# Will this change to a Trainium2 kernel pass its check?

The kernel runs 3 model parts in a row (retnet, hunyuan, clip) on the 8 cores of one Trainium2 chip. It is written with Tile and Bass and kept as a source tree under src/, which a build step joins into one file. The check builds it, runs it in the instruction-level simulator with the race detector on, and compares the outputs with a reference. The source before the change passes.

## The change

~~~diff
--- a/src/common/memory.py
+++ b/src/common/memory.py
@@ -136,7 +136,7 @@
 hunyuan.co     0 1 7
 hunyuan.mean   3
 hunyuan.var    4
-hunyuan.gate   5
+hunyuan.gate   6
 hunyuan.bup    7
 hunyuan.up     0 1 2 3 4 5
 hunyuan.x2     6 7
--- a/src/hunyuan/config.py
+++ b/src/hunyuan/config.py
@@ -20,16 +20,17 @@
     }
 ORDER_QKV = """
 qk0 apply2 apply3 norm1 turn2 mo4 rs4 qkv2 apply4 qk1 mo5 rs5 norm2 qkv3 apply5 turn4 qk2 norm3
-qkv4 norm4 own qkv5 qk3 norm5 max1 qk4 qk5 modo
+qkv4 norm4 own qkv50 qk3 qkv51 norm5 max1 qk4 qk5 modo
 """
+QKV_CUT = 6
 ORDER_HEADS = """
 S00 S01 S02 warm3 R0 S10 S11 S12 E00 R1 M200 E01 M210 M201 E02 M211 M202 E10 M212 E11 V00 R2 M300 E12 V01 M310 M301
 E20 M311 V02 M302 E21 M312 V10 V11 R3 E22 V12 X0 E30 V20 E31 V21 E32 V22 V30 V31 V32 X1
 """
-ORDER_OUTPUT = "text kv0 kn0 kv1 kn1 vecs gateo base warm2 mix0 warm5 mix1 gain share open o0 o4 o8"
+ORDER_OUTPUT = "text kv0 kn0 kv1 kn1 vecs gain share gateo base warm4 mix0 warm2 mix1 open o0 o4 o8"
 ORDER_CROSS = """
-cq0 bco cq1 cn0 cs0 cq2 cn1 cs1 cq3 cn2 ct0 late cs2 cv0 cn3 ct1 cs3 cv1 ct2 modx land warm2 tx0 cv2 ct3
-co0 cv3 tx5 co5 tx8 warm1 co8
+cq0 bco cq1 cn0 cs0 cq2 cn1 cs1 cq3 cn2 ct0 late cs2 cv0 cn3 ct1 cs3 modx cv1 ct2 land warm2 tx0 cv2 ct3
+co0 cv3 tx5 co5 tx8 warm1 modf co8
 """
 PARTS = {0: 5, 5: 8, 8: KT}
 
--- a/src/hunyuan/ffn.py
+++ b/src/hunyuan/ffn.py
@@ -9,15 +9,17 @@
     L.s3 = L.keep("s3", [P, KT, 2], BF)
     two_parts(L, L.s3, L.modT[:, KT:2 * KT])
 @scoped
-def prepare_up(L):
-    nc, s3 = L.nc, L.s3
-    bps, L.bup = L.bank("bup", [P, HT, 2]), L.keep("bup", [P, HT])
+def shift_up(L):
+    L.bup_ps = L.bank("bup", [P, HT, 2])
     for kt in range(KT):
-        w = L.wup.row(kt)
-        products(L, [(bps[:, ht, :], w[:, 128 * ht:128 * ht + 128], s3[:, kt, :], ht == 0 and kt == 0, kt == KT - 1)
+        products(L, [(L.bup_ps[:, ht, :], L.wup.row(kt)[:, 128 * ht:128 * ht + 128], L.s3[:, kt, :], ht == 0 and kt == 0, kt == KT - 1)
                      for ht in range(HT)])
+@scoped
+def scale_up(L):
+    nc, L.bup = L.nc, L.keep("bup", [P, HT])
+    for kt in range(KT):
         nc.vector.tensor_scalar(L.wup.row(kt), L.wup.row(kt), L.modT[:, 2 * KT + kt:2 * KT + kt + 1], None, ALU.mult)
-    nc.vector.tensor_reduce(L.bup[:], bps[:], AXX, ALU.add)
+    nc.vector.tensor_reduce(L.bup[:], L.bup_ps[:], AXX, ALU.add)
     nc.vector.tensor_tensor(L.bup[:], L.bup[:], L.vec["b_up"], ALU.add)
 GATE_TILES = 3
 def own_features(L, engine):
--- a/src/hunyuan/layer.py
+++ b/src/hunyuan/layer.py
@@ -11,8 +11,8 @@
     centre, co_part, cq_group, cq_norm, cross_scores, cross_turn, cross_values, deviation, squares, turn_mix2,
 )
 from src.hunyuan.ffn import (
-    DOWN_COLS, down_empty, down_finish, down_matmul, down_sum, own_gate, prepare_up, residual_rows, split_gate, split_shift,
-    up_first, up_second,
+    DOWN_COLS, down_empty, down_finish, down_matmul, down_sum, own_gate, residual_rows, scale_up, shift_up, split_gate,
+    split_shift, up_first, up_second,
 )
 from src.hunyuan.loads import (
     EARLY, bias_rows, head_rows, plan_cond, plan_down, plan_late_vectors, plan_o, plan_square, plan_text, plan_up, plan_wmod,
@@ -98,7 +98,7 @@
     "open": loads_go_on, "o": o_group,
     "cq": cq_group, "bco": output_bias, "cn": cq_norm, "cs": cross_scores, "ct": cross_turn, "late": lambda L: L.stream.later("w_up", plan_up(L), L.Vall),
     "cv": cross_values, "tx": turn_mix2, "co": co_part,
-    "modx": lambda L: modulate(L, L.wm345, COLS[0:KT], L.heads_block, L.m345, "mod345"), "land": land,
+    "modx": lambda L: modulate(L, L.wm345, COLS[0:KT], L.heads_block, L.m345, "mod345"), "land": land, "modf": ffn_modulation,
 }
 def take_rows(L, handover, y):
     L.y, L.before = y, handover
@@ -119,7 +119,7 @@
     L.wcq, L.wco = square(L, {"w_cq": 4, "w_cq_late": 2}), square(L, {"w_co": 6})
     plan_cq, plan_co = plan_square(L, L.wcq, "w_cq", cut=2), plan_square(L, L.wco, "w_co")
     L.wm345, plan_m345 = plan_wmod(L, "w_mod345", 33 * 128, 33 * 128, pieces=3)
-    L.stream.prefetch("cross", [plan_o(L, slice(EARLY, None)), plan_cq, plan_co[:3], L.gate, plan_m345, plan_co[3:]])
+    L.stream.prefetch("cross", [plan_o(L, slice(EARLY, None)), plan_cq, L.gate, plan_co[:3], plan_m345, plan_co[3:]])
 def output(L):
     residual_tiles(L)
     run(L, ORDER_OUTPUT, STEPS)
@@ -133,17 +133,16 @@
     for i, (k0, k1) in enumerate(((0, 3), (3, KT))):
         block.share(L.cAll[0][:, :, k0:k1, :], L.cT[:, 0, k0:k1, :], f"first{i}")
     squares(L)
+    shift_up(L)
     deviation(L)
     block.share(L.rall[:], L.rstd[:], "rstd")
     block.share(L.cAll[1][:], L.cT[:, 1, :, :], "second")
     L.stream.later("w_down", plan_down(L), L.rall)
     L.nc.scalar.preload_act_table(ACTF.Gelu_apprx_tanh)
     ffn_tiles(L)
-    ffn_modulation(L)
-    prepare_up(L)
-    own_gate(L)
+    scale_up(L)
 def up(L):
-    up_first(L, lambda: residual_rows(L))
+    up_first(L, lambda: (own_gate(L), residual_rows(L)))
     L.recv = [L.take("recv", "recv", [P, 8, SL], BF) for _ in range(NT)]
     for ht in range(HT):
         up_second(L, ht)
--- a/src/hunyuan/qkv.py
+++ b/src/hunyuan/qkv.py
@@ -4,7 +4,7 @@
 from src.common.products import product, turn
 from src.common.tiles import spread
 from src.hunyuan.attention import early_max
-from src.hunyuan.config import D, E, KT, NT, SL
+from src.hunyuan.config import D, E, KT, NT, QKV_CUT, SL
 @scoped
 def ln_moments(L, tt):
     st = L.st[tt] = L.lnst.next()
@@ -32,14 +32,15 @@
             scale, shift = L.mod01[:, KT + kt:KT + kt + 1], L.mod01[:, kt:kt + 1]
             affine(L, act, L.hT[:, kt, 128 * tt:128 * (tt + 2)], tpv[:, kk, :], scale, shift)
 @scoped
-def qkv_matmul(L, tt):
-    qk, vv = L.bank("qk", [P, 2, SL]), L.bank("v", [P, SL])
-    for kt in range(KT):
+def qkv_matmul(L, tt, half=None):
+    if not half:
+        L.acc[tt] = L.bank("qk", [P, 2, SL]), L.bank("v", [P, SL])
+    qk, vv = L.acc[tt]
+    for kt in {None: range(KT), 0: range(0, QKV_CUT), 1: range(QKV_CUT, KT)}[half]:
         lhs, ends = L.hT[:, kt, 128 * tt:128 * tt + 128], kt == KT - 1
         for i in range(2):
             product(L, qk[:, i, :], [(lhs, L.wqkv[i][:, kt, :])], opens=i == 0 and kt == 0, closes=ends, shared=True)
-        product(L, vv[:], [(lhs, L.wqkv[2][:, kt, :])], opens=kt == 0, closes=ends)
-    L.acc[tt] = qk, vv
+        product(L, vv[:], [(lhs, L.wqkv[2][:, kt, :])], opens=kt == 0, closes=ends, shared=half is not None)
 @scoped
 def qkv_norm(L, tt):
     add = L.nc.vector.tensor_tensor
--- a/src/hunyuan/text.py
+++ b/src/hunyuan/text.py
@@ -21,11 +21,11 @@
     z = L.ztext.next()
     bias = L.bckv[:].rearrange("p (a e) -> p a e", e=E)
     L.nc.vector.tensor_tensor(z[:], kv[:].rearrange("p a (h e) -> p (a h) e", e=E), bias, ALU.add)
-    L.nc.gpsimd.tensor_copy(L.vc[:, i, :, 0:E], z[:, 2:4, :])
+    L.nc.vector.tensor_copy(L.vc[:, i, :, 0:E], z[:, 2:4, :])
     L.kz[i] = z
 @scoped
 def text_norm(L, i):
-    L.kn[i] = rms_heads(L, L.kz[i][:, 0:2, :], L.zntext.next()[:, 0:2, :])
+    L.kn[i] = rms_heads(L, L.kz[i][:, 0:2, :], L.zntext.next()[:, 0:2, :], L.nc.vector)
 @scoped
 def text_gain(L):
     tq = L.bank("textk", [P, 2, 2, 128], BF)
--- a/src/schedule.py
+++ b/src/schedule.py
@@ -6,7 +6,7 @@
 from src.retnet import layer as retnet
 BETWEEN = """
 r:x3 h:w0 h:begin0 h:small0 h:sq0 r:D0 r:X5 r:x2 r:x4 r:x5 r:n2 r:U2 h:index h:cond0 r:D1 h:mod0 r:F0 r:t2 r:n3 r:U3
-h:mod1 h:wo0 r:D2 h:mod2 r:F1 r:t3 r:n4 h:mod3 h:mo0 r:U4 h:store0 h:heads0 h:early0 h:bias0 r:D3 h:gains0 r:F2 r:t4 r:n5 h:mo1 r:U5
+h:mod1 h:wo0 r:D2 h:mod2 r:F1 r:t3 r:n4 h:mod3 h:mo0 r:U4 h:store0 h:heads0 h:early0 h:bias0 r:D3 h:gains0 r:t4 r:F2 r:n5 h:mo1 r:U5
 """
 LAST = """
 h:store1 h:tables0 h:rs0 h:rs1 r:D4 h:apply0 h:apply1 r:t5 h:finish0 r:D5 r:F3 h:turn0 r:F4 h:mo2 h:rs2
~~~

## Review

The diff moves hunyuan.gate from bank 5 to bank 6 in src/common/memory.py and keeps the bup bank open across deviation and ffn_tiles. Which other bank names share banks 5, 6 and 7 in the table around that hunk, and how does the file turn a name into a bank?

~~~text
$ cat -n src/common/memory.py | sed -n '84,163p'
84	139232  19456  clip.softmax          clip.start        clip.layers
85	160096  15360  clip.yall             hunyuan.up        clip.layers
86	175456 1536   clip.heads_a          hunyuan.down      clip.layers
87	211680 1152   clip.vown_a           hunyuan.down      clip.layers
88	176992 7040   clip.heads            clip.start        clip.layers
89	184032  3200   clip.x                clip.start        clip.layers
90	187232  6400   clip.hid              clip.start        clip.layers
91	193888  5120   clip.koth             hunyuan.down      clip.layers
92	199520  7680   clip.y                clip.start        clip.layers
93	207200  4480   clip.norm2            clip.start        clip.layers
94	"""
95	BANKS = """
96	retnet.v       0 7 6 0 0 0
97	retnet.g       5 4 3 2 2 6
98	retnet.qk      2 1 2 6 1 3
99	retnet.pre     0 5
100	retnet.st      2 7 1 7 5 7 2 4
101	retnet.mix     0 4 5 3 4 1
102	retnet.mixT    5 3 4 6 6 0
103	retnet.o       1 7 5 7 6 7
104	retnet.x1      5 3 2 3 2 7
105	retnet.u       4 5
106	retnet.hidT    1 6 6 6 6 6
107	retnet.d       0 1 2 3
108	retnet.sum     7
109	
110	hunyuan.cond   7
111	hunyuan.mod    7 7 3
112	hunyuan.bqkv   6
113	hunyuan.heads  7
114	hunyuan.vec    6
115	hunyuan.turn   0 1 2
116	hunyuan.qk     3 4
117	hunyuan.v      5 6
118	hunyuan.turnqk 7
119	hunyuan.max    0 1 2 3 4 5 0 1 2 0 1 5
120	hunyuan.half   0 1
121	hunyuan.exp    2 4
122	hunyuan.row    7
123	hunyuan.pv     6
124	hunyuan.text   0 1
125	hunyuan.kv     4 5
126	hunyuan.textk  6
127	hunyuan.xown   1 2
128	hunyuan.mix    3
129	hunyuan.o      0 1 2
130	hunyuan.cq     0 1
131	hunyuan.cqn    2
132	hunyuan.cs     3 4 7 3 0 1 4 7
133	hunyuan.cturn  5
134	hunyuan.cpv    6
135	hunyuan.mix2   2
136	hunyuan.co     0 1 7
137	hunyuan.mean   3
138	hunyuan.var    4
139	hunyuan.gate   5
140	hunyuan.bup    7
141	hunyuan.up     0 1 2 3 4 5
142	hunyuan.x2     6 7
143	hunyuan.warm   6 7 6 6 6 6
144	
145	clip.mm        0 1 2
146	clip.s         3 4
147	clip.t         6 7 5
148	"""
149	AREAS = {name: (int(lo), int(size), STAGES.index(a), STAGES.index(b))
150	         for lo, size, name, a, b in (line.split() for line in PLAN.splitlines() if line)}
151	TURNS = {kind: [int(b) for b in banks] for kind, *banks in (line.split() for line in BANKS.splitlines() if line)}
152	def check():
153	    for name, (lo, size, a, b) in AREAS.items():
154	        assert 0 <= lo and lo + size <= END and lo % 32 == 0 and a <= b, name
155	        for other, (lo2, size2, a2, b2) in AREAS.items():
156	            apart = lo + size <= lo2 or lo2 + size2 <= lo or b < a2 or b2 < a
157	            assert other == name or apart, (name, other)
158	    assert all(0 <= b < 8 for banks in TURNS.values() for b in banks)
~~~

The table, from before the change, gives bank 5 to hunyuan.gate (the diff makes it 6), bank 6 to x2, warm and cpv among others, and bank 7 to bup, x2, cs and co among others; the conversion from name to list is TURNS at line 151. Hazards to settle: bup and x2 sharing bank 7, gate and x2 sharing bank 6, s3 read by shift_up before it exists, modf's bank, the split qkv group, queue order. What do ffn.py's functions take and write?

~~~text
$ cat -n src/hunyuan/ffn.py | sed -n '1,80p'
1	import concourse.bass as bass
2	from src.common.names import ACTF, ALU, AXX, BF, P
3	from src.common.order import scoped
4	from src.common.products import product, products, summed, turn
5	from src.common.tiles import rows, spread
6	from src.hunyuan.config import D, HALF, HT, KT, OWN, SL
7	from src.hunyuan.mod import two_parts
8	def split_shift(L):
9	    L.s3 = L.keep("s3", [P, KT, 2], BF)
10	    two_parts(L, L.s3, L.modT[:, KT:2 * KT])
11	@scoped
12	def prepare_up(L):
13	    nc, s3 = L.nc, L.s3
14	    bps, L.bup = L.bank("bup", [P, HT, 2]), L.keep("bup", [P, HT])
15	    for kt in range(KT):
16	        w = L.wup.row(kt)
17	        products(L, [(bps[:, ht, :], w[:, 128 * ht:128 * ht + 128], s3[:, kt, :], ht == 0 and kt == 0, kt == KT - 1)
18	                     for ht in range(HT)])
19	        nc.vector.tensor_scalar(L.wup.row(kt), L.wup.row(kt), L.modT[:, 2 * KT + kt:2 * KT + kt + 1], None, ALU.mult)
20	    nc.vector.tensor_reduce(L.bup[:], bps[:], AXX, ALU.add)
21	    nc.vector.tensor_tensor(L.bup[:], L.bup[:], L.vec["b_up"], ALU.add)
22	GATE_TILES = 3
23	def own_features(L, engine):
24	    core = L.m.index(engine)
25	    return core * KT // 8 - core // 7, (core * KT % 8) * (SL // KT) + core // 7 * 128
26	def split_gate(L):
27	    L.m5 = L.keep("m5", [P, GATE_TILES, 2], BF)
28	    first, _ = own_features(L, L.nc.vector)
29	    two_parts(L, L.m5, L.modT[:, bass.ds(first + 3 * KT, GATE_TILES)])
30	@scoped
31	def own_gate(L):
32	    ps = L.bank("gate", [P, 4, 128])
33	    for i in range(GATE_TILES):
34	        product(L, ps[:, i, :], [(L.m5[:, i, j:j + 1].to_broadcast([P, 128]), L.ident[:]) for j in range(2)])
35	    _, at = own_features(L, L.nc.scalar)
36	    L.nc.scalar.copy(L.gsl[:], rows(ps[:])[:, bass.ds(at, SL)])
37	@scoped
38	def residual_rows(L):
39	    gb = L.keep("gb5", [P, KT])
40	    L.nc.vector.tensor_tensor(gb[:], L.modT[:, 3 * KT:4 * KT], L.vec["b_down"], ALU.mult)
41	    xb = L.take("xb", "xb", [P, KT, OWN], BF)
42	    L.nc.vector.tensor_tensor(xb[:], L.x2T[:], spread(gb[:], OWN), ALU.add)
43	    for m0, m1 in ((0, 6), (6, KT)):
44	        tp = L.bank("x2", [P, 8, 128], BF)
45	        turn(L, [(tp[0:OWN, m - m0, :], xb[:, m, :]) for m in range(m0, m1)])
46	        L.nc.scalar.copy(L.x2rows[:, 128 * m0:128 * m1], rows(tp[0:OWN, 0:m1 - m0, :]))
47	    L.cross_block.send(L.x2tok[:], L.x2rows[:], "x2tok", rearrange="R (t j) (S n) -> S (R j) t n", sizes={"j": 16, "n": SL})
48	def _up_term(L, hf, ht, kt):
49	    return L.wup.row(kt)[:, 128 * ht:128 * ht + 128], L.cAll[hf][:, :, kt, :]
50	def _up_finish(L, up, hf, ht):
51	    u = L.u3.next()
52	    L.nc.vector.tensor_tensor(u[:], up[:], L.rall[:, :, HALF * hf:HALF * hf + HALF], ALU.mult)
53	    dst = L.hid[:, ht, 3 * hf:3 * hf + 3, :].rearrange("p i (r j) -> p r i j", r=8)
54	    L.nc.scalar.activation(dst, u[:].rearrange("p r (i j) -> p r i j", j=16), ACTF.Gelu_apprx_tanh, bias=L.bup[:, ht:ht + 1])
55	@scoped
56	def up_first(L, meanwhile):
57	    ups = [L.bank("up", [P, 8, HALF]) for _ in range(HT)]
58	    for kt in range(KT):
59	        for ht in range(HT):
60	            product(L, ups[ht][:], [_up_term(L, 0, ht, kt)], opens=kt == 0, closes=kt == KT - 1)
61	    meanwhile()
62	    for ht in range(HT):
63	        _up_finish(L, ups[ht], 0, ht)
64	@scoped
65	def up_second(L, ht):
66	    _up_finish(L, summed(L, "up", [P, 8, HALF], [_up_term(L, 1, ht, kt) for kt in range(KT)]), 1, ht)
67	DOWN_COLS = slice(0, 512), slice(512, 1024), slice(1024, D)
68	@scoped
69	def down_matmul(L, host, tt, cols):
70	    n, d = cols.stop - cols.start, host.bank("mm", [P, 512])
71	    product(L, d[:, 0:n], [(L.hid[:, ht, tt, :], L.wdn.row(ht)[:, cols]) for ht in range(HT)])
72	    return d
73	@scoped
74	def down_empty(L, tt, d, part, cols):
75	    L.nc.scalar.copy(part[:, cols], d[:, 0:cols.stop - cols.start])
76	    if cols is DOWN_COLS[-1]:
77	        L.down_block.send(L.recv[tt][:], part[:], f"recv{tt}", rearrange="R p (S n) -> S p R n", sizes={"n": SL})
78	@scoped
79	def down_sum(L, host, tt):
80	    return summed(host, "t", [P, SL], [(L.ident[:], L.recv[tt][:, c, :]) for c in range(8)])
~~~

In ffn.py the x2 bank is opened in residual_rows at line 44, after up_first's first-half products, and own_gate opens the gate bank at line 32. Both run in the meanwhile call at line 61 under the diff, and gsl is written on the scalar engine. In what order does layer.py run ffn, ffn_tiles, ffn_modulation and the stages, and what do these lines say of the L.bank helper?

~~~text
$ cat -n src/hunyuan/layer.py | sed -n '76,154p'
76	    L.heads_block.all_sent("sent_keys", 1, [L.kc])
77	    L.stream.open_gate(L.gate, L.kc, L.nc.gpsimd)
78	    L.heads_block.all_sent("sent_values", 1, [L.vc])
79	def ffn_modulation(L):
80	    finish_mod(L, L.m345[:], 1, 4)
81	    split_gate(L)
82	    split_shift(L)
83	def land(L):
84	    own_tiles(L)
85	    L.cross_block = open_block(L, [*L.cAll, L.rall, L.x2tok], "first0 first1 second rstd x2tok")
86	STEPS = {
87	    "w": first_weights, "small": small_loads, "wo": second_weights, "sq": first_square, "store": store_early, "begin": begin, "heads": lambda L, _: head_tiles(L), "tables": begin_norm, "cond": lambda L, _: silu_cond(L),
88	    "early": lambda L, _: turn_early_vectors(L), "bias": lambda L, _: spread_qkv_bias(L),
89	    "gains": lambda L, _: turn_head_vectors(L),
90	    "mod": modulate_first,
91	    "finish": finish_first, "mo": ln_moments, "rs": ln_rstd, "apply": ln_apply,
92	    "turn": turn_tiles, "qkv": qkv_matmul, "norm": qkv_norm, "own": share_own_rows, "index": read_index,
93	    "modo": lambda L: modulate(L, L.wm2, COLS[0:KT], L.heads_block, L.m2, "mod2"), "qk": qk_turn, "max": early_max,
94	    "E": exp_scores, "V": weigh_values, "M": maxima, "S": last_max, "R": max_row, "X": send_mix,
95	    "warm": lambda L, n: L.warm(n), "text": text_turn,
96	    "kv": text_kv, "kn": text_norm, "vecs": turn_vectors, "gateo": lambda L: finish_mod(L, L.m2[:], 0, 1),
97	    "base": residual_base, "mix": turn_mix, "gain": text_gain, "share": text_share,
98	    "open": loads_go_on, "o": o_group,
99	    "cq": cq_group, "bco": output_bias, "cn": cq_norm, "cs": cross_scores, "ct": cross_turn, "late": lambda L: L.stream.later("w_up", plan_up(L), L.Vall),
100	    "cv": cross_values, "tx": turn_mix2, "co": co_part,
101	    "modx": lambda L: modulate(L, L.wm345, COLS[0:KT], L.heads_block, L.m345, "mod345"), "land": land,
102	}
103	def take_rows(L, handover, y):
104	    L.y, L.before = y, handover
105	def project(L):
106	    attention_tiles(L)
107	    exchanged_tiles(L)
108	    L.heads_block = open_block(
109	        L, [L.m2, L.m345, L.xown, L.Kall, L.Vall, *L.mixg], "mod2 mod345 xown keys values mix0 mix1 sent_keys sent_values")
110	    L.stream.hold([L.before.landed[NT - 1]])
111	    for tt in range(2, NT):
112	        L.before.store(tt)
113	    L.stream.prefetch("text", [plan_text(L), plan_late_vectors(L)])
114	    text_tiles(L)
115	    run(L, ORDER_QKV, STEPS)
116	def attention(L):
117	    run(L, ORDER_HEADS, STEPS)
118	    L.gate = L.stream.gate("keys_sent")
119	    L.wcq, L.wco = square(L, {"w_cq": 4, "w_cq_late": 2}), square(L, {"w_co": 6})
120	    plan_cq, plan_co = plan_square(L, L.wcq, "w_cq", cut=2), plan_square(L, L.wco, "w_co")
121	    L.wm345, plan_m345 = plan_wmod(L, "w_mod345", 33 * 128, 33 * 128, pieces=3)
122	    L.stream.prefetch("cross", [plan_o(L, slice(EARLY, None)), plan_cq, plan_co[:3], L.gate, plan_m345, plan_co[3:]])
123	def output(L):
124	    residual_tiles(L)
125	    run(L, ORDER_OUTPUT, STEPS)
126	def cross(L):
127	    L.x2T = L.xpT
128	    cross_tiles(L)
129	    run(L, ORDER_CROSS, STEPS)
130	def second_norm(L):
131	    block = L.cross_block
132	    centre(L)
133	    for i, (k0, k1) in enumerate(((0, 3), (3, KT))):
134	        block.share(L.cAll[0][:, :, k0:k1, :], L.cT[:, 0, k0:k1, :], f"first{i}")
135	    squares(L)
136	    deviation(L)
137	    block.share(L.rall[:], L.rstd[:], "rstd")
138	    block.share(L.cAll[1][:], L.cT[:, 1, :, :], "second")
139	    L.stream.later("w_down", plan_down(L), L.rall)
140	    L.nc.scalar.preload_act_table(ACTF.Gelu_apprx_tanh)
141	    ffn_tiles(L)
142	    ffn_modulation(L)
143	    prepare_up(L)
144	    own_gate(L)
145	def up(L):
146	    up_first(L, lambda: residual_rows(L))
147	    L.recv = [L.take("recv", "recv", [P, 8, SL], BF) for _ in range(NT)]
148	    for ht in range(HT):
149	        up_second(L, ht)
150	    L.handover = Handover(L, "handover.second", NT, SL)
151	    L.down_block = L.handover.open([f"{n}{tt}" for n in ("recv", "rows") for tt in range(NT)], also=L.recv)
152	SPARE = NT - 1
153	def down(L, host):
154	    for tt in range(NT):
~~~

The diff leaves the bup tile open past the end of the scoped shift_up function and likewise the qk and v tiles past the first half of qkv_matmul. Where are scoped, bank and TURNS defined, and where do s3, gsl, split_shift, split_gate, ffn_modulation and ffn_tiles stand in src/?

~~~text
$ grep -rnE 'def (scoped|bank|modulate|ffn_modulation|ffn_tiles|product|products|rms_heads|warm|land|run|loads_go_on|two_parts|squares|deviation|keep|take)\b|TURNS|split_shift|split_gate|\bgsl\b|L\.m5\b|"mod345"|modT\b|ORDER_|L\.gate\b|"warm' src
src/retnet/config.py:28:ORDER_START = """
src/retnet/config.py:34:ORDER_EMPTY = "V0 G0 V1 G1 V2 G2"
src/retnet/config.py:35:ORDER_ATTN = """
src/retnet/config.py:42:ORDER_LAST_MIX = "pv5 ln5 o2 gate5 r2 T5"
src/retnet/config.py:43:ORDER_FFN = "O3 n0 X2 U0 X3 O4 t0 n1 U1 X4 O5 t1"
src/retnet/layer.py:5:from src.retnet.config import CW, EARLY, NB, NJ, ORDER_ATTN, ORDER_EMPTY, ORDER_FFN, ORDER_LAST_MIX
src/retnet/layer.py:37:    run(L, ORDER_EMPTY, STEPS)
src/retnet/layer.py:43:    run(L, ORDER_ATTN, STEPS)
src/retnet/layer.py:45:    run(L, ORDER_LAST_MIX, STEPS)
src/retnet/layer.py:55:    run(L, ORDER_FFN, STEPS)
src/retnet/start.py:8:    CW, DV, FIRST, GR, GRANULES, LATER, LATER_W, NB, NJ, ORDER_START, WARM, XPARTS,
src/retnet/start.py:114:        for word in ORDER_START.split():
src/retnet/plan.py:74:def ffn_tiles(L):
src/hunyuan/cross.py:82:def squares(L):
src/hunyuan/cross.py:85:def deviation(L):
src/hunyuan/config.py:21:ORDER_QKV = """
src/hunyuan/config.py:25:ORDER_HEADS = """
src/hunyuan/config.py:29:ORDER_OUTPUT = "text kv0 kn0 kv1 kn1 vecs gateo base warm2 mix0 warm5 mix1 gain share open o0 o4 o8"
src/hunyuan/config.py:30:ORDER_CROSS = """
src/hunyuan/output.py:12:    L.nc.vector.tensor_tensor(L.gb[:], L.modT[:, 0:KT], L.vec["b_o"], ALU.mult)
src/hunyuan/output.py:31:    nc.vector.tensor_tensor(u[:, 0:n, :], acc[:, 0:n, :], spread(L.modT[:, g:g + n], OWN), ALU.mult)
src/hunyuan/layer.py:9:from src.hunyuan.config import D, HT, KT, NT, ORDER_CROSS, ORDER_HEADS, ORDER_OUTPUT, ORDER_QKV, OWN, SL
src/hunyuan/layer.py:14:    DOWN_COLS, down_empty, down_finish, down_matmul, down_sum, own_gate, prepare_up, residual_rows, split_gate, split_shift,
src/hunyuan/layer.py:56:def modulate(L, pieces, cols, block, every, name):
src/hunyuan/layer.py:72:    mod_finish(L, every, L.modT[:, a * KT:b * KT], L.vec["b_mod"][:, a * KT:b * KT])
src/hunyuan/layer.py:75:def loads_go_on(L):
src/hunyuan/layer.py:77:    L.stream.open_gate(L.gate, L.kc, L.nc.gpsimd)
src/hunyuan/layer.py:79:def ffn_modulation(L):
src/hunyuan/layer.py:81:    split_gate(L)
src/hunyuan/layer.py:82:    split_shift(L)
src/hunyuan/layer.py:83:def land(L):
src/hunyuan/layer.py:95:    "warm": lambda L, n: L.warm(n), "text": text_turn,
src/hunyuan/layer.py:101:    "modx": lambda L: modulate(L, L.wm345, COLS[0:KT], L.heads_block, L.m345, "mod345"), "land": land,
src/hunyuan/layer.py:115:    run(L, ORDER_QKV, STEPS)
src/hunyuan/layer.py:117:    run(L, ORDER_HEADS, STEPS)
src/hunyuan/layer.py:118:    L.gate = L.stream.gate("keys_sent")
src/hunyuan/layer.py:122:    L.stream.prefetch("cross", [plan_o(L, slice(EARLY, None)), plan_cq, plan_co[:3], L.gate, plan_m345, plan_co[3:]])
src/hunyuan/layer.py:125:    run(L, ORDER_OUTPUT, STEPS)
src/hunyuan/layer.py:129:    run(L, ORDER_CROSS, STEPS)
src/hunyuan/plan.py:13:    def keep(self, name, shape, dtype=F32):
(75 lines in all)
~~~

layer.py shows ffn_modulation followed by split_gate and split_shift at lines 79 to 82, ffn_tiles after deviation at 141, and the gate opened by loads_go_on at 77; bank and scoped were not shown. The match at plan.py:13 points to the tile helpers. What do keep, bank, warm and ffn_tiles in hunyuan/plan.py do, and in which areas do m5, s3, gsl and modT lie?

~~~text
$ cat -n src/hunyuan/plan.py | sed -n '1,80p'
1	from src.common.arena import Tenant
2	from src.common.machine import Layer
3	from src.common.names import BF, F32, P
4	from src.common.products import keep_warm
5	from src.common.tiles import filled
6	from src.hunyuan.config import D, E, EPS, H, HALF, HT, KT, M_TXT, NT, OWN, SL, T
7	PER_TILE = "st xn acc qn kn kz wqkv squared weights turned"
8	class Hunyuan(Layer):
9	    def __init__(self, m, ins, out):
10	        super().__init__(m, Tenant(m.arena, "hunyuan"), ins, out)
11	        for name in PER_TILE.split():
12	            setattr(self, name, {})
13	    def keep(self, name, shape, dtype=F32):
14	        return self.take("keep", name, shape, dtype)
15	    def warm(self, n):
16	        keep_warm(self, self.bank("warm", [P, 512]), self.ones, n)
17	def modulation_tiles(L):
18	    L.m01, L.m2, L.m345 = (L.keep(f"mall{n}", [P, 8, n]) for n in (22, 11, 33))
19	def constants(L):
20	    L.ones = filled(L.nc.vector, L.keep("ones", [P, 512], BF), 1.0)
21	    L.eps = filled(L.nc.vector, L.keep("eps", [P, 1]), EPS)
22	    L.modT, L.gsl = L.keep("modT", [P, 66]), L.keep("gsl", [P, SL])
23	def head_tiles(L):
24	    nc = L.nc
25	    L.qT, L.kT = (L.take("qkv", n, [P, 2, T], BF) for n in ("qT", "kT"))
26	    L.V = L.take("qkv", "V", [P, NT, 2, E + 1], BF)
27	    nc.gpsimd.memset(L.qT[64:128, :, :], 0.0)
28	    nc.gpsimd.memset(L.kT[64:128, :, :], 0.0)
29	    nc.gpsimd.memset(L.kT[96:97, :, :], 1.0)
30	    nc.gpsimd.memset(L.V[:, :, :, E:E + 1], 1.0)
31	def exchanged_tiles(L):
32	    take, ring = (lambda *how: L.take("heads", *how)), (lambda *how: L.mem.ring("heads", *how))
33	    L.Kall = take("Kall", [P, 8, 2, M_TXT], BF)
34	    L.Vall = take("Vall", [P, 8, 2, 2, E + 1], BF)
35	    L.mixg = [take(f"mixg{hf}", [HALF, 8, SL], BF) for hf in range(2)]
36	    L.ztext, L.zntext = ring("ztext", [P, 4, E], F32, 2), ring("zntext", [P, 4, E], BF, 2)
37	    L.xown = take("xown", [OWN, 8, *L.before.slot], L.before.dtype)
38	    L.u = ring("u", [P, 4, OWN], F32, 2)
39	def norm_tiles(L):
40	    L.xh = L.mem.ring("norm", "xh", [P, D], BF, 4)
41	    L.lnst = L.mem.ring("keep", "lnst", [P, 3], F32, 4)
42	    L.triples = filled(L.nc.vector, L.keep("triples", [P, 6 * -(-KT // 2) * 2]), P // 2)
43	def qkv_tiles(L):
44	    L.hT = L.take("hT", "hT", [P, KT, T], BF)
45	    L.z, L.zn = L.mem.ring("z", "z", [P, 4, E], F32, 3), L.mem.ring("z", "zn", [P, 4, E], BF, 4)
46	    L.sq, L.ss = L.mem.ring("keep", "sq", [P, E], BF, 2), L.mem.ring("keep", "ss", [P, 4], F32, 4)
47	def attention_tiles(L):
48	    ring = L.mem.ring
49	    L.pt, L.mix = ring("scores", "pt", [P, NT, 384], BF, 3), ring("scores", "mix", [P, 3, SL], BF, 2)
50	    L.neg, L.negb = ring("keep", "neg", [P, 3, 2], F32, 4), ring("keep", "negb", [P, 3], BF, 4)
51	    L.rec = ring("keep", "rec", [P, 3], F32, 2)
52	    L.units = [{"id": (hf, h), "neg": L.neg.next()} for hf in range(2) for h in range(2)]
53	    for hf in range(2):
54	        L.units[2 * hf]["mix"] = L.units[2 * hf + 1]["mix"] = L.mix.next()
55	def residual_tiles(L):
56	    L.xpT, L.x1T = (L.take("residual", n, [P, KT, OWN]) for n in ("xpT", "x1T"))
57	    L.x1b, L.mixT = (L.take(n, n, [P, KT, OWN], BF) for n in ("x1b", "mixT"))
58	def cross_tiles(L):
59	    L.qc = L.take("own", "qc", [E, H, OWN], BF)
60	    take, ring = (lambda *how: L.take("cross", *how)), (lambda *how: L.mem.ring("cross", *how))
61	    L.p, L.cpt = ring("p", [OWN, 4, M_TXT], BF, 2), ring("cpt", [P, 8, OWN], BF, 2)
62	    L.mix2, L.mix2T = take("mix2", [OWN, H, E], BF), take("mix2T", [P, KT, OWN], BF)
63	    L.q2 = ring("q2", [E, 4, OWN], BF, 2)
64	    L.x2b, L.csq = take("x2b", [P, KT, OWN], BF), take("csq", [P, 2, KT, HALF], BF)
65	    L.cneg, L.crec = (L.mem.ring("keep", n, [OWN, 4], F32, 2) for n in ("cneg", "crec"))
66	    L.rq = L.keep("rq", [OWN, H])
67	def own_tiles(L):
68	    L.rstd = L.take("rstd", "rstd", [P, OWN])
69	    L.cT = L.take("own", "cT", [P, 2, KT, HALF], BF)
70	    L.x2rows = L.take("own", "x2rows", [OWN, D], BF)
71	    L.rall = L.take("own", "rall", [P, 8, OWN])
72	    L.x2tok = L.take("x2tok", "x2tok", [P, NT, SL], BF)
73	    L.cAll = [L.take("gathered", "cAll", [P, 8, KT, HALF], BF) for _ in range(2)]
74	def ffn_tiles(L):
75	    ring = L.mem.ring
76	    L.hid = L.take("hid", "hid", [P, HT, NT, P], BF)
77	    L.part, L.u3 = ring("part", "part", [P, D], BF, 3), ring("up", "u3", [P, 8, HALF], F32, 3)
78	    L.gated, L.o = ring("down", "gated", [P, SL], F32, 2), ring("o", "o", [P, SL], BF, NT)
~~~

hunyuan/plan.py shows ffn_tiles taking hid, part, u3, gated and o and opening no bank, and modT as one [P, 66] keep tile; bank itself was not there, and warm passes through it at line 16. Where in src/common are bank, scoped, keep_warm, shared, closes and the release of a tile defined?

~~~text
$ grep -rnE 'def |release|TURNS|shared|scope|priority|class ' src/common/order.py
2:def run(L, order, steps):
6:def weave(order, layers):
11:def chain(*steps):
12:    def all_of_them(L, *digits):
16:def scoped(fn):
17:    def step(L, *args, **kw):
19:        with L.nc.named_scope(tag):
22:def after(m, later, earlier, reason="loads go between the exchanges"):
24:def beside(m, later, earlier, reason="other quadrants of the PSUM bank"):
26:def seen_by(engine, tiles):
~~~

Same origin: the call to bank in warm and the shared keyword in qkv_matmul. Which lines of src/common define bank, the two product helpers, rings, and the stream gate?

~~~text
$ grep -rnE 'def (bank|product|products|summed|keep_warm|turn|gate|open_gate|prefetch|later|hold|take|ring|next|run|scoped|share|send|all_sent)\b|TURNS|shared' src/common
src/common/products.py:1:def product(m, out, terms, opens=True, closes=True, shared=False):
src/common/products.py:5:            out, lhs, rhs, start=opens and i == 0, stop=closes and i == len(terms) - 1, skip_group_check=shared)
src/common/products.py:7:def summed(L, kind, shape, terms):
src/common/products.py:11:def products(m, sums):
src/common/products.py:14:def turn(m, pairs):
src/common/products.py:25:def keep_warm(m, ps, const, n):
src/common/handover.py:18:    def send(self, b, src, name):
src/common/handover.py:36:    def all_sent(self):
src/common/arena.py:1:from src.common.memory import AREAS, END, TURNS, check
src/common/arena.py:14:        self.serial, self.turns = 0, dict.fromkeys(TURNS, 0)
src/common/arena.py:21:    def bank(self, kind, shape, dtype):
src/common/arena.py:24:        bank, name = TURNS[kind][turn % len(TURNS[kind])], kind.replace(".", "_")
src/common/arena.py:33:    def take(self, name, shape, dtype):
src/common/arena.py:36:    def ring(self, name, shape, dtype, n):
src/common/arena.py:43:    def next(self, shape=None):
src/common/arena.py:54:    def take(self, area, name, shape, dtype=F32):
src/common/arena.py:58:    def ring(self, area, name, shape, dtype, n):
src/common/arena.py:60:    def bank(self, kind, shape, dtype=F32):
src/common/stream.py:45:    def prefetch(self, name, plan):
src/common/stream.py:57:    def later(self, name, loads, arrived):
src/common/stream.py:61:    def hold(self, tiles):
src/common/stream.py:63:    def gate(self, name):
src/common/stream.py:65:    def open_gate(self, gate, tile, engine):
src/common/order.py:2:def run(L, order, steps):
src/common/order.py:16:def scoped(fn):
src/common/vectors.py:12:    def turn(self, kind, area="keep", dtype=F32):
src/common/memory.py:151:TURNS = {kind: [int(b) for b in banks] for kind, *banks in (line.split() for line in BANKS.splitlines() if line)}
src/common/memory.py:158:    assert all(0 <= b < 8 for banks in TURNS.values() for b in banks)
src/common/exchange.py:13:            replica_groups=CHIP, sems=len(names) if self.opened else RING, shared_outs=[t[:] for t in landing], **how))
src/common/exchange.py:22:    def share(self, dst, src, name, **how):
src/common/exchange.py:24:    def send(self, dst, src, name, sent=None, alone=False, **how):
src/common/exchange.py:29:    def all_sent(self, sent, n, sources):
src/common/arms.py:37:    def send(self, kind, build, mask, sources, landing, increments, receivers=range(CORES)):
src/common/planner.py:22:    def run(self, start, cost):
src/common/planner.py:38:    def later(self, cost, emit):
src/common/planner.py:121:    def take(self, cost):
src/common/planner.py:182:    def later(self, cost, emit):
src/common/planner.py:194:    def run(self, strands, dry):
~~~

The grep places bank at arena.py:21 and 60, with take at 33 and 54, and order.py shows scoped only entering a named scope. How does bank pick and free a bank, so that the bup tile held from shift_up to scale_up and the qkv halves stay valid, and how does take wait for an older tile on the same bytes?

~~~text
$ cat -n src/common/arena.py | sed -n '1,64p'
1	from src.common.memory import AREAS, END, TURNS, check
2	from src.common.names import BF, F32, U16
3	BANK = 2048
4	def width(shape, dtype):
5	    size = 2 if dtype in (BF, U16) else 4
6	    for n in shape[1:]:
7	        size *= n
8	    return -(-size // 32) * 32
9	class Arena:
10	    def __init__(self, tc, stack):
11	        check()
12	        self.sbuf = stack.enter_context(tc.sbuf_pool(name="arena", bufs=1))
13	        self.psum = stack.enter_context(tc.psum_pool(name="banks", bufs=1))
14	        self.serial, self.turns = 0, dict.fromkeys(TURNS, 0)
15	    def area(self, name):
16	        return Area(self, name, *AREAS[name][:2])
17	    def place(self, name, shape, dtype, offset):
18	        self.serial += 1
19	        assert offset + width(shape, dtype) <= END, name
20	        return self.sbuf.tile(shape, dtype, name=f"{name}_{self.serial}", offset=offset)
21	    def bank(self, kind, shape, dtype):
22	        self.serial += 1
23	        turn, self.turns[kind] = self.turns[kind], self.turns[kind] + 1
24	        bank, name = TURNS[kind][turn % len(TURNS[kind])], kind.replace(".", "_")
25	        return self.psum.tile(shape, dtype, name=f"{name}_{self.serial}", offset=BANK * bank)
26	class Area:
27	    def __init__(self, arena, name, start, size):
28	        self.arena, self.name, self.start, self.size = arena, name, start, size
29	        self.taken = 0
30	    def at(self, name, shape, dtype, offset=0):
31	        assert offset + width(shape, dtype) <= self.size, (self.name, name, offset, self.size)
32	        return self.arena.place(name, shape, dtype, self.start + offset)
33	    def take(self, name, shape, dtype):
34	        offset, self.taken = self.taken, self.taken + width(shape, dtype)
35	        return self.at(name, shape, dtype, offset)
36	    def ring(self, name, shape, dtype, n):
37	        offset, size = self.taken, width(shape, dtype)
38	        self.taken += n * size
39	        return Ring(self, name, [offset + k * size for k in range(n)], shape, dtype)
40	class Ring:
41	    def __init__(self, area, name, places, shape, dtype):
42	        self.area, self.name, self.places, self.shape, self.dtype, self.turn = area, name, places, shape, dtype, 0
43	    def next(self, shape=None):
44	        place, self.turn = self.places[self.turn % len(self.places)], self.turn + 1
45	        return self.area.at(self.name, shape or self.shape, self.dtype, place)
46	class Tenant:
47	    def __init__(self, arena, layer):
48	        self.arena, self.layer, self.areas = arena, layer, {}
49	    def area(self, name):
50	        full = name if name in AREAS else f"{self.layer}.{name}"
51	        if full not in self.areas:
52	            self.areas[full] = self.arena.area(full)
53	        return self.areas[full]
54	    def take(self, area, name, shape, dtype=F32):
55	        return self.area(area).take(name, shape, dtype)
56	    def at(self, area, name, shape, dtype=F32, offset=0):
57	        return self.area(area).at(name, shape, dtype, offset)
58	    def ring(self, area, name, shape, dtype, n):
59	        return self.area(area).ring(name, shape, dtype, n)
60	    def bank(self, kind, shape, dtype=F32):
61	        return self.arena.bank(f"{self.layer}.{kind}", shape, dtype)
~~~

shift_up now reads w_up on the tensor engine ahead of deviation, and the gate moves ahead of the first w_co pieces. The hazard is a weight placed on bytes that deviation still reads, or a stream that never opens. Where does the plan place w_up, w_co, cross, own, norm, keep and the other hunyuan areas, and for which stages?

~~~text
$ cat -n src/common/memory.py | sed -n '1,80p'
1	STAGES = (
2	    "retnet.start retnet.attention retnet.ffn retnet.down retnet.more retnet.last "
3	    "hunyuan.qkv hunyuan.attention hunyuan.query hunyuan.cross hunyuan.up hunyuan.down clip.start clip.layers"
4	).split()
5	END = 212832
6	PLAN = """
7	0       256    ident                 retnet.start      clip.layers
8	
9	256     9632   retnet.keep           retnet.start      retnet.last
10	9888    24672  retnet.xts            retnet.start      retnet.last
11	34560   56320  retnet.proj           retnet.start      retnet.attention
12	34560   36864  retnet.ffn            retnet.ffn        retnet.last
13	90880   20480  retnet.right          retnet.start      retnet.attention
14	72544   64     retnet.y_stats        retnet.ffn        retnet.last
15	86624   2048   retnet.hid            retnet.ffn        retnet.last
16	88704   8256   retnet.x1             retnet.ffn        retnet.down
17	96960   8256   retnet.x1_late        retnet.ffn        retnet.more
18	105216  2048   retnet.hidT           retnet.ffn        retnet.last
19	111360  576    retnet.small          retnet.start      retnet.last
20	111936  7264   retnet.turned         retnet.start      retnet.down
21	119200  11328  retnet.early          retnet.start      retnet.ffn
22	130528  16384  retnet.w_o            retnet.start      retnet.ffn
23	146912  16384  retnet.w_up           retnet.start      retnet.more
24	163296  24576  retnet.landing        retnet.start      retnet.attention
25	187872  24576  retnet.landing_late   retnet.start      retnet.ffn
26	
27	107264  3264   own_rows              retnet.down       hunyuan.qkv
28	186176  26112  handover.first        retnet.down       hunyuan.qkv
29	113632  16896  handover.second       hunyuan.down      clip.start
30	
31	256     33728  hunyuan.heads         hunyuan.qkv       hunyuan.cross
32	33984   384    hunyuan.rstd          hunyuan.cross     hunyuan.up
33	34560   13824  hunyuan.text          hunyuan.qkv       hunyuan.attention
34	34560   11072  hunyuan.own           hunyuan.query     hunyuan.up
35	45632   2112   hunyuan.x2tok         hunyuan.query     hunyuan.down
36	72608  5632   hunyuan.w_o_mid       hunyuan.attention hunyuan.query
37	174912 11264  hunyuan.w_o_first     retnet.ffn        hunyuan.query
38	194624 14080  hunyuan.w_o_late      hunyuan.attention hunyuan.query
39	48384   16896  hunyuan.w_up          hunyuan.cross     hunyuan.up
40	65280   8448   hunyuan.part          hunyuan.up        hunyuan.down
41	79360   8448   hunyuan.residual      hunyuan.query     hunyuan.up
42	71424   1120   hunyuan.bias_rows     retnet.down       retnet.last
43	79360   7040   hunyuan.z             retnet.last       hunyuan.qkv
44	88672   8288   hunyuan.qkv           retnet.more       hunyuan.attention
45	97280   15936  hunyuan.scores        hunyuan.attention hunyuan.attention
46	88992   17856  hunyuan.cross         hunyuan.query     hunyuan.cross
47	88992   1408   hunyuan.down          hunyuan.up        hunyuan.down
48	208736  2112   hunyuan.o             hunyuan.down      hunyuan.down
49	96160   2112   hunyuan.xb            hunyuan.up        hunyuan.up
50	106848  4608   hunyuan.up            hunyuan.up        hunyuan.up
51	113632  5632   hunyuan.w_mod2        retnet.more       hunyuan.qkv
52	119264  11264  hunyuan.norm          retnet.down       hunyuan.qkv
53	113632  16896  hunyuan.w_mod345      hunyuan.attention hunyuan.query
54	113632  16896  hunyuan.gathered      hunyuan.cross     hunyuan.up
55	130528  12672  hunyuan.keep          retnet.down       hunyuan.down
56	143200  16896  hunyuan.hT            retnet.last       hunyuan.qkv
57	163296  11616  hunyuan.w_qkv         retnet.ffn        hunyuan.qkv
58	143200  30976  hunyuan.w_co          hunyuan.attention hunyuan.cross
59	107264 2112   hunyuan.mixT          hunyuan.query     hunyuan.query
60	143200  16896  hunyuan.recv          hunyuan.down      hunyuan.down
61	72608  11264  hunyuan.w_mod01       retnet.ffn        retnet.down
62	48384  22528  hunyuan.w_cq          hunyuan.attention hunyuan.query
63	186176 8448   hunyuan.w_cq_late     hunyuan.attention hunyuan.query
64	208736  2112   hunyuan.x1b           hunyuan.query     hunyuan.query
65	176992  16896  hunyuan.w_down        hunyuan.up        hunyuan.down
66	199520  9216   hunyuan.hid           hunyuan.up        hunyuan.down
67	
68	256     20480  clip.w_qkv            hunyuan.up        clip.layers
69	20736   2560   clip.masks            hunyuan.up        clip.layers
70	23296   2048   clip.small            hunyuan.up        clip.layers
71	25344   6400   clip.part             hunyuan.down      clip.layers
72	31744   2240   clip.first            hunyuan.up        clip.start
73	33984   10240  clip.normed           hunyuan.down      clip.start
74	33984   14208  clip.mlp              clip.layers       clip.layers
75	48384   25600  clip.w_up             clip.start        clip.layers
76	73984   12800  clip.h                hunyuan.down      clip.layers
77	86784   1920   clip.recv_c           hunyuan.down      clip.layers
78	92544  2560   clip.hv_a             hunyuan.down      clip.start
79	88704  6400   clip.norm             clip.layers       clip.layers
80	95328   2560   clip.voth             hunyuan.down      clip.layers
~~~

The diff places L.gate before plan_co[:3] in the prefetch call, and open_gate runs in the open step; the grep points to stream.py:45-65. Does a load that stands behind the gate ever have to finish before the open step can run, and how do later and hold order the w_up loads?

~~~text
$ cat -n src/common/stream.py | sed -n '1,76p'
1	from contextlib import contextmanager
2	from dataclasses import dataclass
3	from src.common.names import BF, P
4	from src.common.order import after as start_after, seen_by
5	RING = 36
6	@dataclass
7	class Load:
8	    out: object
9	    src: object
10	    queue: str = "bulk"
11	    tile: object = None
12	    behind: object = None
13	class Stream:
14	    def __init__(self, m):
15	        self.m, nc = m, m.nc
16	        self.ring = [m.tc.alloc_semaphore(f"load{i}") for i in range(RING)]
17	        self.turn, self.flight = 0, []
18	        self.queues = {"bulk": nc.sync, "small": nc.scalar, "own": nc.gpsimd}
19	    @contextmanager
20	    def section(self, name, groups, done, marks=None):
21	        loads = {n: group for n, group in groups.items() if isinstance(group, list)}
22	        assert len(loads) <= RING
23	        sems = {n: self.ring[(self.turn + i) % RING] for i, n in enumerate(loads)}
24	        self.turn += len(loads)
25	        unnamed = []
26	        for n, group in loads.items():
27	            tiles = {id(load.tile): load.tile for load in group if load.tile is not None}
28	            done[sems[n], 16 * len(group)] = list(tiles.values())
29	            if marks and not tiles:
30	                unnamed.append(marks[len(unnamed)][:])
31	                done[sems[n], 16 * len(group)] = unnamed[-1:]
32	        with self.m.nc.named_scope("load_" + name), self.m.tc.tile_critical(name=name, done=done):
33	            if unnamed:
34	                self.queues["bulk"].clobber_nop([self.queues["bulk"].lower_ap(ap) for ap in unnamed])
35	            for n, group in groups.items():
36	                if n not in loads:
37	                    self.queues["bulk"].wait_ge(group, 1)
38	                    continue
39	                for load in group:
40	                    queue, src = self.queues[load.queue], load.src() if callable(load.src) else load.src
41	                    if load.behind:
42	                        queue.wait_ge(sems[load.behind], 16 * len(loads[load.behind]))
43	                    queue.dma_start(out=load.out, in_=src).then_inc(sems[n], 16)
44	            yield sems
45	    def prefetch(self, name, plan):
46	        with self.section("load_" + name, dict(enumerate(plan)), {}):
47	            pass
48	    def load(self, loads, after=None, depth=None):
49	        for load in loads:
50	            one = self.queues[load.queue].dma_start(out=load.out, in_=load.src)
51	            if after is not None:
52	                start_after(self.m, one, after)
53	            if depth and len(self.flight) >= depth:
54	                start_after(self.m, one, self.flight[-depth], reason="limit the weight loads in flight")
55	            if depth:
56	                self.flight.append(one)
57	    def later(self, name, loads, arrived):
58	        with self.m.nc.named_scope("load_" + name):
59	            self.hold([arrived])
60	            self.load(loads)
61	    def hold(self, tiles):
62	        seen_by(self.queues["bulk"], tiles)
63	    def gate(self, name):
64	        return self.m.tc.alloc_semaphore(name)
65	    def open_gate(self, gate, tile, engine):
66	        seen_by(engine, [tile]).then_inc(gate, 1)
67	class Tiled:
68	    def __init__(self, L, areas, n, cols, per):
69	        self.per, self.chunks = per, []
70	        for area, count in areas.items():
71	            for i in range(count):
72	                k0 = per * len(self.chunks)
73	                k = min(per, n - k0)
74	                self.chunks.append((k0, k, L.at(area, area, [P, k, cols], BF, 2 * cols * per * i)))
75	    def row(self, kt):
76	        return self.chunks[kt // self.per][2][:, kt % self.per, :]
~~~

stream.py shows the gate as a wait on the bulk queue with behind keyed, in a prefetch, by list position, and the plan keeps w_up (48384 to 65280) apart from cross (88992 to 106848); bank rotates per kind. Those lines did not show whether behind names a shifted position, rms_heads takes an engine, or which banks finish_mod, squares, deviation and retnet's swapped F2 and t4 use: where are these?

~~~text
$ grep -rnE 'behind ?=|def (rms_heads|finish_mod|mod_finish|two_parts|run|plan_square)\b|(bank|summed)\(.*"(hidT|d|sum|mod|mean|var|co|cs|gate|bup|x2|up|warm)"|"(t|F|D|U)": |^(KT|HT|GATE)|HT.* = |hidT' src
src/retnet/layer.py:21:    "O": chain(out_proj, residual), "X": send_x1, "n": second_rms, "U": chain(up_proj, gelu),
src/retnet/layer.py:22:    "t": turn_hid, "D": down_proj, "F": finish,
src/retnet/plan.py:19:    "rs rv leps qk_ps v_ps g_ps qk V sg st_ps pT mix_ps ln mixg mixT mr o_ps x1 x1b x1s x1r rs2 u_ps hid hidT recv "
src/retnet/plan.py:27:    "hid": ("hid", [P, DV], BF, 2), "hidT": ("hidT", [P, NE, P], BF, 2), "y_stats": ("y_stats", [P, 6 * NJ], F32, 1), "part": ("ffn", [P, D], BF, 3),
src/retnet/ffn.py:38:    L.hidT[b] = L.rings["hidT"].next()
src/retnet/ffn.py:39:    turn_strided(L, L.bank("hidT", [P, NE, P], BF), L.hid[b], NE, L.hidT[b])
src/retnet/ffn.py:43:        ps = summed(L, "d", [P, 512], [(L.hidT[b][:, j, :], L.wdn[j][:, n:n + 512]) for j in range(NE)])
src/retnet/ffn.py:49:        total = summed(L, "sum", [P, CW], [(L.ident[:], recv[:, c, :]) for c in range(CORES)])[:]
src/retnet/loads.py:30:        Load(L.xs[:], lambda: L.ins["x"][:, cols()].rearrange("(b t) d -> t b d", t=P), "own", behind=XS_AFTER),
src/hunyuan/cross.py:34:        s = L.bank("cs", [OWN, 2, M_TXT])
src/hunyuan/cross.py:67:        L.co_ps = [L.bank("co", [P, 4, OWN]) for _ in range(3)]
src/hunyuan/cross.py:77:    mean = L.bank("mean", [P, OWN])
src/hunyuan/cross.py:86:    var = L.bank("var", [P, OWN])
src/hunyuan/config.py:3:KT = D // P
src/hunyuan/config.py:7:HT = HID // P
src/hunyuan/output.py:8:    L.heads_block.send(L.xown[:], L.y[:], "xown", rearrange="R (S j) t f -> S (t j) R f", sizes={"j": 16, "t": 6})
src/hunyuan/layer.py:71:def finish_mod(L, every, a, b):
src/hunyuan/plan.py:16:        keep_warm(self, self.bank("warm", [P, 512]), self.ones, n)
src/hunyuan/mod.py:20:def two_parts(L, out, v):
src/hunyuan/mod.py:26:        self.ps = L.bank("mod", [P, len(pieces) * len(cols), 2])
src/hunyuan/mod.py:43:def mod_finish(L, every, dst, bias):
src/hunyuan/attention.py:47:                       rearrange="R (S j) t f -> S (t j) R f", sizes={"j": 16, "t": 3})
src/hunyuan/ffn.py:14:    bps, L.bup = L.bank("bup", [P, HT, 2]), L.keep("bup", [P, HT])
src/hunyuan/ffn.py:22:GATE_TILES = 3
src/hunyuan/ffn.py:32:    ps = L.bank("gate", [P, 4, 128])
src/hunyuan/ffn.py:44:        tp = L.bank("x2", [P, 8, 128], BF)
src/hunyuan/ffn.py:57:    ups = [L.bank("up", [P, 8, HALF]) for _ in range(HT)]
src/hunyuan/ffn.py:66:    _up_finish(L, summed(L, "up", [P, 8, HALF], [_up_term(L, 1, ht, kt) for kt in range(KT)]), 1, ht)
src/hunyuan/loads.py:36:def plan_square(L, w, name, cut=1):
src/hunyuan/qkv.py:60:def rms_heads(L, z, zn, engine=None, meanwhile=None):
src/common/order.py:2:def run(L, order, steps):
src/common/memory.py:18:105216  2048   retnet.hidT           retnet.ffn        retnet.last
src/common/memory.py:106:retnet.hidT    1 6 6 6 6 6
src/common/planner.py:22:    def run(self, start, cost):
src/common/planner.py:194:    def run(self, strands, dry):
~~~

The grep shows a behind assignment in retnet/loads.py:30 alone, rms_heads with an engine parameter at qkv.py:60, and hidT and sum banks apart; mod_finish's body was not shown. Three co banks (0, 1, 7) open at cross.py:67. When are the co banks read last, and does squares or deviation open bank 7 or need something behind the w_up products?

~~~text
$ cat -n src/hunyuan/cross.py | sed -n '26,98p'
26	    ss = L.bank("cqn", [OWN, 4])
27	    for i in range(4):
28	        product(L, ss[:, i:i + 1], [(L.squared[g][:, i, :], L.ones[0:E, 0:1])])
29	    rsqrt_act(L, L.rq[:, 4 * g:4 * g + 4], ss[:], 1.0 / E, L.eps[0:OWN])
30	@scoped
31	def cross_scores(L, g):
32	    neg, sc = L.cneg.next(), []
33	    for i in range(0, 4, 2):
34	        s = L.bank("cs", [OWN, 2, M_TXT])
35	        for k in range(2):
36	            h = 4 * g + i + k
37	            product(L, s[:, k, :], [(L.qc[0:E, h, :], L.Kall[0:E, h // 2, h % 2, :])])
38	        negated_max(L, neg[:, i:i + 2], s[:])
39	        sc.append(s)
40	    L.nc.vector.tensor_tensor(neg[:], neg[:], L.rq[:, 4 * g:4 * g + 4], ALU.mult)
41	    p = L.weights[g] = L.p.next()
42	    for i in range(4):
43	        h = 4 * g + i
44	        exponents(L, p[:, i, :], sc[i // 2][:, i % 2, :], bias=neg[:, i:i + 1], scale=L.rq[:, h:h + 1])
45	@scoped
46	def cross_turn(L, g):
47	    tp = L.bank("cturn", [P, 8, OWN], BF)
48	    turn(L, [(tp[:, 2 * i + k, :], L.weights[g][:, i, 128 * k:128 * k + 128]) for i in range(4) for k in range(2)])
49	    L.turned[g] = L.cpt.next()
50	    L.nc.vector.tensor_copy(L.turned[g][:], tp[:])
51	@scoped
52	def cross_values(L, g):
53	    pv, pt = L.bank("cpv", [OWN, 4, E + 1]), L.turned[g]
54	    for i in range(4):
55	        h = 4 * g + i
56	        product(L, pv[:, i, :], [(pt[:, 2 * i + k, :], L.Vall[:, h // 2, k, h % 2, :]) for k in range(2)])
57	    weighted_means(L, L.mix2[:, 4 * g:4 * g + 4, :], pv, L.crec.next()[:], E)
58	@scoped
59	def turn_mix2(L, m0):
60	    tp, m1 = L.bank("mix2", [P, 8, OWN], BF), PARTS[m0]
61	    turn_blocks(L, tp, rows(L.mix2[:]), range(m0, m1))
62	    L.nc.vector.tensor_copy(L.mix2T[:, m0:m1, :], tp[:, 0:m1 - m0, :])
63	@scoped
64	def co_part(L, k0):
65	    k1 = PARTS[k0]
66	    if k0 == 0:
67	        L.co_ps = [L.bank("co", [P, 4, OWN]) for _ in range(3)]
68	    for g in range(0, KT, 4):
69	        n, acc = min(4, KT - g), L.co_ps[g // 4]
70	        products(L, [(acc[:, mm, :], L.wco.row(kt)[:, 128 * (g + mm):128 * (g + mm) + 128], L.mix2T[:, kt, :],
71	                      mm == 0 and kt == 0, kt == KT - 1) for mm in range(n) for kt in range(k0, k1)])
72	        if k1 == KT:
73	            L.nc.vector.tensor_tensor(L.x2T[:, g:g + n, :], acc[:, 0:n, :], L.x1T[:, g:g + n, :], ALU.add)
74	            L.nc.scalar.copy(L.x2b[:, g:g + n, :], L.x2T[:, g:g + n, :])
75	@scoped
76	def centre(L):
77	    mean = L.bank("mean", [P, OWN])
78	    feature_sum(L, mean[:], L.ones, [L.x2b[:, m, :] for m in range(KT)])
79	    for hf in range(2):
80	        ts = slice(HALF * hf, HALF * hf + HALF)
81	        centred(L, L.cT[:, hf, :, :], mean[:, ts].unsqueeze(1).to_broadcast([P, KT, HALF]), L.x2T[:, :, ts], D)
82	def squares(L):
83	    L.nc.vector.tensor_tensor(L.csq[:], L.cT[:], L.cT[:], ALU.mult)
84	@scoped
85	def deviation(L):
86	    var = L.bank("var", [P, OWN])
87	    feature_sum(L, var[:], L.ones, [L.csq[:, :, m, :] for m in range(KT)])
88	    rsqrt_act(L, L.rstd[:], var[:], 1.0 / D, L.eps[:])
~~~

cross.py answers the question: co_part reads its banks last at line 73, before centre, and squares and deviation open none but var, bank 4; deviation reads csq, ones and eps, and csq lies apart from w_up. Left open: the bodies of mod_finish (called at layer.py:72), text_share, exchange.py and run were not read. Does the check on the changed kernel agree with a pass?

## Verdict

1. The change splits prepare_up around deviation, moves own_gate into up_first, advances modf, gain, share and the load gate, splits qkv5, and swaps F2 and t4.
2. Weightiest risk: PSUM. Previously gate (bank 5) was copied before up_first took banks 0-5. Now own_gate runs while those are held (ffn.py:57-61); bank 5 would block, but memory.py moves gate to bank 6. Its scalar copy (ffn.py:36) precedes x2 in bank 6 (line 44).
3. bup holds bank 7 until the reduce in scale_up. Between them deviation takes var, bank 4 (cross.py:86), and ffn_tiles takes no bank (plan.py:74-78). co's bank 7 is read last at cross.py:73; x2's second bank comes after the reduce.
4. shift_up waits for w_up before deviation. w_up (48384-65280) avoids cross (88992-106848); its load waits for Vall, while w_down waits for rall, so there is no cycle.
5. modx takes bank 3 after cs1's exponents read it (cross.py:42-44); cs3 has banks 4 and 7.
6. The gate delays plan_co, first used by co0, after open (stream.py:36-38).
7. The qkv5 banks 4 and 6 stay held; qk3 uses bank 7.
8. t4 uses bank 6; F2 takes no bank.
9. Open: text_share, mod_finish, run and exchange bodies were not read; tile tracking likely orders the vector copy of vc. Weighed as small.

Forecast: passes.

## The check

~~~text
tile_stack_retnet_hunyuan_clip_b.py: 50 modules, 3173 lines
Relative error of output 0 in the simulator: 4.580e-03
Relative error of output 1 in the simulator: 5.369e-03
Relative error of output 2 in the simulator: 6.714e-03
1 passed
~~~

## What the pass rests on

The run passed, with relative errors from 4.580e-03 to 6.714e-03. In bank 5 the gate tile would meet the sixth up tile, which _up_finish reads later. How does Tile treat a tile placed on bytes of one that still has reads to come: which lines speak of release, slots or offset?

~~~text
$ grep -rnE 'waiting for tile slot|waiting on|released|overlap|offset: |def tile\(|use after|already released' lib/concourse/tile.py
(library or docs, not printed)
~~~

The grep in lib/concourse/tile.py points to lines 1581 (the tile method), 2147 and 2724; it did not show what happens to a tile whose bytes are placed anew. Does the text at the tile method say when an older tile at the same offset is released, and what a later access to that tile does?

~~~text
$ cat -n lib/concourse/tile.py | sed -n '1575,1654p'
(library or docs, not printed)
~~~

Lines 1581-1618 cover single-tile pools with a hand-run free and did not answer how a pool with offsets releases older tiles. arena.py:25 passes an offset to psum.tile. Which pages of docs describe offset tiles, the release of a tile and the failure when a slot never frees?

~~~text
$ grep -rnE 'offset=|release|tile slot|deadlock' docs
(library or docs, not printed)
~~~

The docs grep points to docs/trainium-docs/programming-models/02-tile.md:48, which says tiles with offsets may overlap and that Tile adds waits of a tile's first write. The whole rule was cut off. What happens if an older tile on those bytes has a reader that comes later in program order, as ups[5] in bank 5 would have?

~~~text
$ cat -n docs/trainium-docs/programming-models/02-tile.md | sed -n '46,68p'
(library or docs, not printed)
~~~

02-tile.md line 48 answers: a first write waits until the earlier tile on its bytes has had its last use, so gate in bank 5 would wait for _up_finish of ups[5]. A cycle then needs fixed program order on the scalar engine, where the copy of gate precedes the Gelus. Does src/ set a manual schedule or otherwise fix that order?

~~~text
$ grep -rnE 'manual_schedule|TileContext|tile_context|schedul|priority|import concourse.tile|add_manual_dep' src
src/main.py:2:from src import schedule
src/main.py:16:        stack.enter_context(tc.manual_schedule())
src/main.py:22:        schedule.first_layer(R, H)
src/main.py:23:        schedule.second_layer(R, H, C)
src/main.py:24:        schedule.third_layer(H, C)
src/common/order.py:23:    m.tc.add_manual_dep(later.ins, earlier.ins.name, DATA, reason=reason)
~~~

The result answers: main.py:16 enters tc.manual_schedule(), so engine order likely follows the program. The scalar copy of gate then precedes the Gelus of up_first, and u3 has three slots at plan.py:77. Does the kernel still build if gate alone goes back to bank 5?

Bank 6 keeps the gate tile off the six up tiles, which hold banks 0 to 5 when own_gate runs inside up_first. In bank 5 the gate products wait for the last read of ups[5] in _up_finish. That vector read follows the fourth u3 tile, whose slot waits for the first Gelu. The Gelu stands on the scalar engine behind own_gate's copy, which waits for the gate products. This cycle should stop the build.

~~~diff
--- a/src/common/memory.py
+++ b/src/common/memory.py
@@ -136,7 +136,7 @@
 hunyuan.co     0 1 7
 hunyuan.mean   3
 hunyuan.var    4
-hunyuan.gate   6
+hunyuan.gate   5
 hunyuan.bup    7
 hunyuan.up     0 1 2 3 4 5
 hunyuan.x2     6 7
~~~

Deadlock: Tile's scheduler refuses the kernel at the build, with the gate tile of own_gate waiting for the slot of the up tile in bank 5, before any core runs.

~~~text
tile_stack_retnet_hunyuan_clip_b.py: 50 modules, 3173 lines
E   concourse.bass_interp.DeadlockException: Deadlock detected!
E   Tile hunyuan_gate_705_4438 (needed by I-4439, InstMatmult from src/common/products.py:4) is waiting for a slot of tag 'offset=10240 bytes=2048 bufs=1 align_bytes=32' of pool 'banks' (bufs=1); all of that tag's slots are held by hunyuan_up_704_4370.
E   Tile u3_713_4477 (needed by I-4478, InstTensorTensor from src/hunyuan/ffn.py:54) is waiting for a slot of tag 'offset=106848 bytes=1536 bufs=1 align_bytes=32' of pool 'arena' (bufs=1); all of that tag's slots are held by u3_710_4468.
E   If the tiles on a line above must be live at the same time, raise bufs= for their tag or give some of them another tag.
E   If tiles on the same bytes must be live at the same time, give one of them other bytes, for example with offset= or a larger ring window.
Core 0 deadlocked waiting for tile slot hunyuan_gate_705_4438 (space=PSUM, bytes=262144, tag=Some("offset=10240 bytes=2048 bufs=1 align_bytes=32_banks_98")) in I-4439
Core 0 deadlocked waiting for tile slot u3_713_4477 (space=SB, bytes=196608, tag=Some("offset=106848 bytes=1536 bufs=1 align_bytes=32_arena_95")) in I-4478
(cores stuck: [0]; every core's waits and its program are in check.log)
1 failed
~~~

## Why

The change calls own_gate inside up_first, after the first products and before _up_finish reads the six up tiles in banks 0 to 5. src/common/memory.py moves hunyuan.gate to bank 6, outside those banks, and the changed kernel passed. With only that line set back to bank 5, the build stopped in a deadlock: hunyuan_gate_705 waited for the slot at offset 10240, held by hunyuan_up_704, and u3_713 for the slot held by u3_710. The message does not print the link between the two waits; the code suggests own_gate's scalar copy, written ahead of the Gelus that read the u3 tiles. The runs do not isolate bup, the load gate, modf or the qkv5 split. Here gate in bank 5 failed between the up products and their reads; bank 6 there, and bank 5 ahead of up_first, held.

Read before the verdict: src/common/memory.py:84-163, src/hunyuan/ffn.py:1-80, src/hunyuan/layer.py:76-154, src/hunyuan/plan.py:1-80, src/common/arena.py:1-64, src/common/memory.py:1-80, src/common/stream.py:1-76, src/hunyuan/cross.py:26-98.
